# Will this change to a Trainium2 kernel pass its check?

The kernel runs 3 model parts in a row (beit, qwen317, starcoder3) on the 8 cores of one Trainium2 chip. It is written with Tile and Bass and kept as a source tree under src/, which a build step joins into one file. The check builds it, runs it in the instruction-level simulator with the race detector on, and compares the outputs with a reference. The source before the change passes.

## The change

~~~diff
--- a/src/order/qwen.py
+++ b/src/order/qwen.py
@@ -19,9 +19,7 @@
     at = q_qkv.turn(k, at, 0)
     at = b_mlp.down(k, at, 0, 2, turned0, 2, (1,))
     at = q_attn.score(k, at, 0, n)
-    n = at.n
     at = q_qkv.product(k, at, 1, 9)
-    stream.issue(k, star.loads(k, 0, (s.pn, n + 1)), 2)
     n = at.n
     at = q_attn.turn(k, at, 0, u)
     turned1 = at.n
@@ -57,8 +55,10 @@
     return at, done, at.w - 1
 def mlp(k, at, attention_done, beit_down):
     nc, s = k.nc, k.s
-    stream.issue(k, star.loads(k, 1, attention_done), 3)
-    stream.issue(k, star.loads(k, 2, (s.pw, 2 * at.w)), 3)
+    stream.issue(k, qwen.loads(k, 4, ((s.got[13], 16),)), 5)
+    stream.issue(k, star.loads(k, 0, attention_done), 5)
+    stream.issue(k, star.loads(k, 1, None), 5)
+    stream.issue(k, star.loads(k, 2, (s.pw, 2 * at.w)), 5)
     step, turned = [at], []
     def turn(m, made):
         def stage():
@@ -81,9 +81,9 @@
     w = at.w
     for h in range(2):
         q_mlp.block(k, w, w, 1, 0, h, 14)
-    stream.issue(k, star.loads(k, 3, (s.pw, 2 * w + 2)), 4)
-    stream.issue(k, star.loads(k, 4, None), 4)
-    stream.issue(k, star.loads(k, 5, (s.pw, 2 * w + 4)), 4)
+    stream.issue(k, star.loads(k, 3, (s.pw, 2 * w + 2)), 6)
+    stream.issue(k, star.loads(k, 4, (s.sent[17], 16)), 6)
+    stream.issue(k, star.loads(k, 5, (s.pw, 2 * w + 4)), 6)
     norm.table(k)
     n = at.n
     step[0] = s_tok.arrive_sum(k, q_tok.leave(k, at, 0, 15), 0, n)
--- a/src/order/start.py
+++ b/src/order/start.py
@@ -23,6 +23,6 @@
     stream.issue(k, qwen.loads(k, 0))
     stream.issue(k, beit.mlp_loads(k))
     stream.issue(k, qwen.loads(k, 1), 4)
-    stream.issue(k, qwen.loads(k, 2), 2)
-    stream.issue(k, qwen.loads(k, 3, ((s.cp, 12), None)), 2)
+    stream.issue(k, qwen.loads(k, 2, ((s.got[30], 16),)), 5)
+    stream.issue(k, qwen.loads(k, 3, ((s.got[9], 16), (s.sent[10], 16), (s.cp, 12))), 6)
 
--- a/src/qwen317/plan.py
+++ b/src/qwen317/plan.py
@@ -37,11 +37,12 @@
         yield "qwgate0", half(0, "gate", 0), gates[1]
     elif part == 2:
         yield "qwgate1", half(0, "gate", 1), gates[0]
+    elif part == 3:
         for h in range(2):
             yield f"qwup{h}", half(1, "up", h), gates[h]
+        yield "qdown0", by_rows(t.qdown_w, ins["qwen317_w_down"], 0), gates[2]
     else:
-        for i in range(2):
-            yield f"qdown{i}", by_rows(t.qdown_w, ins["qwen317_w_down"], i), gates[i]
+        yield "qdown1", by_rows(t.qdown_w, ins["qwen317_w_down"], 1), gates[0]
 def small(k, eng):
     ins, t, sem = k.ins, k.t, k.s.vec2
     for i, n in enumerate(("cos", "sin")):
~~~

## Review

The diff moves the stream.issue call for star.loads part 0, adds one for the new qwen.loads part 4, and changes gates and the last argument of several calls. This look at the changed order file is to show where those calls stand and which steps run between them.

~~~text
$ cat -n src/order/qwen.py | sed -n '1,80p'
1	from src.beit import mlp as b_mlp
2	from src.beit.config import REST
3	from src.common import exchange, norm, stream
4	from src.common.warm import warm
5	from src.qwen317 import attention as q_attn, mlp as q_mlp, plan as qwen, qkv as q_qkv, tokens as q_tok
6	from src.starcoder3 import plan as star, tokens as s_tok
7	def attention(k, at, turned0, turned4):
8	    nc, s = k.nc, k.s
9	    u = at.soft
10	    at = q_qkv.product(k, at, 0, 8)
11	    at = q_qkv.rotate(k, at, 0)
12	    at = b_mlp.down(k, at, 0, 2, turned0, 2, (0,))
13	    b_mlp.table(k)
14	    one = at.n
15	    at = b_mlp.up(k, at, 1, 4)
16	    b_mlp.activate(k, 3, one, turned4)
17	    norm.table(k)
18	    n = at.n
19	    at = q_qkv.turn(k, at, 0)
20	    at = b_mlp.down(k, at, 0, 2, turned0, 2, (1,))
21	    at = q_attn.score(k, at, 0, n)
22	    n = at.n
23	    at = q_qkv.product(k, at, 1, 9)
24	    stream.issue(k, star.loads(k, 0, (s.pn, n + 1)), 2)
25	    n = at.n
26	    at = q_attn.turn(k, at, 0, u)
27	    turned1 = at.n
28	    at = b_mlp.turn(k, at, 3, one)
29	    at = q_attn.mix(k, at, 0, n)
30	    n = at.n - 1
31	    at = q_qkv.rotate(k, at, 1)
32	    for eng in (nc.scalar, nc.vector):
33	        for x in (5, 6):
34	            eng.wait_ge(s.sent[x], 16)
35	    at = q_attn.project(k, at, 0, n, 10)
36	    at = b_mlp.down(k, at, 1, 3, turned1, 2, (0,))
37	    n = at.n
38	    at = q_qkv.turn(k, at, 1)
39	    at = b_mlp.down(k, at, 1, 3, turned1, 2, (1,))
40	    at = q_attn.score(k, at, 1, n)
41	    b_mlp.table(k)
42	    two = at.n
43	    at = b_mlp.up(k, at, 2, 31)
44	    b_mlp.activate(k, 4, two, turned0)
45	    norm.table(k)
46	    at = q_tok.enter_sum(k, at, 0, 10)
47	    n = at.n
48	    at = q_attn.turn(k, at, 1, u + 2)
49	    turned2 = at.n
50	    at = b_mlp.turn(k, at, 4, two)
51	    at = q_tok.enter_finish(k, at, 0, 13)
52	    at = q_attn.mix(k, at, 1, n)
53	    n = at.n - 1
54	    at = q_attn.project(k, at, 1, n, 11)
55	    done = (s.pw, 2 * at.w)
56	    at = b_mlp.down(k, at, 2, 4, turned2, 30)
57	    return at, done, at.w - 1
58	def mlp(k, at, attention_done, beit_down):
59	    nc, s = k.nc, k.s
60	    stream.issue(k, star.loads(k, 1, attention_done), 3)
61	    stream.issue(k, star.loads(k, 2, (s.pw, 2 * at.w)), 3)
62	    step, turned = [at], []
63	    def turn(m, made):
64	        def stage():
65	            turned.append(step[0].n)
66	            step[0] = q_mlp.turn(k, step[0], m, made, 0)
67	        return stage
68	    w = at.w
69	    for i in range(2):
70	        for h in range(2):
71	            q_mlp.block(k, w + i, w, 0, i, h, 13, turn(0, w + 1) if i and h else None)
72	            if (i, h) == (0, 0):
73	                step[0] = q_tok.enter_sum(k, step[0], 1, 11)
74	            if (i, h) == (0, 1):
75	                norm.table(k)
76	                step[0] = q_tok.enter_finish(k, step[0], 1, 14)
77	    at = q_mlp.down(k, step[0]._replace(w=w + 2), 0, w + 1, turned[0], 10)
78	    q_attn.send(k, 15, 0, (at.w - 2, at.w - 1))
79	    nc.gpsimd.wait_ge(s.got[15], 16)
80	    b_mlp.send(k, 12, REST, [beit_down])
~~~

Line 24 issues star.loads part 0 inside attention, line 60 part 1 behind attention_done, and n of line 22 is used at line 24 before line 25 resets it. From the plan.py hunk of the diff: which tiles and gates belong to qwen.loads parts 2 to 4?

~~~text
$ cat -n src/qwen317/plan.py | sed -n '1,62p'
1	from src.common import arena
2	from src.common.arena import stack
3	from src.common.stream import by_features, by_rows
4	from src.common.types import BF, F32
5	VECTORS = ("qwen317_g_a", "qwen317_g_m", "starcoder3_g_m", "starcoder3_b_m")
6	STARTS = (0, 16, 32, 56, 80)
7	A = arena.ACTS
8	ROWS = [
9	    *stack(4_160, 0, 9, ("qvec", [128, 80], BF), ("qvecf", [128, 80], F32), ("qms", [128, 2, 3], F32), ("qy", [128, 32, 16], BF)),
10	    *stack(arena.QWEN_W, 0, 3, ("qqkv_w", [128, 16, 512], BF), ("qo_w", [128, 2, 2048], BF)),
11	    *stack(arena.QWEN_W + 24_576, 0, 5, ("qgu_w", [128, 2, 16, 768], BF)),
12	    *stack(arena.QWEN_W + 73_728, 1, 5, ("qdown_w", [128, 6, 2048], BF)),
13	    *stack(arena.BEIT_W, 3, 3, ("qn", [128, 3, 128], F32), ("qsw", [128, 3, 128], F32), ("qv", [128, 3, 128], F32),
14	           ("qkt", [128, 3, 256], BF), ("qp", [128, 4, 256], BF)),
15	    *stack(A, 3, 3, ("qrot", [128, 2, 384], BF), ("qval", [128, 2, 128], BF), ("qpts", [128, 2, 512], BF), ("qmix", [128, 2, 256], BF)),
16	    *stack(arena.QWEN_W + 93_184, 0, 0, ("qgs", [128, 2, 2, 128], F32)),
17	    *stack(A + 62_720, 0, 3, ("qcg", [128, 2, 3, 128], F32), ("qsg", [128, 2, 3, 128], F32), ("qcs", [128, 2, 2, 64], BF), ("qg", [128, 2, 128], BF)),
18	    *stack(A + 62_720, 5, 9, ("qrows", [33, 3072], BF)),
19	    *stack(6_144, 2, 3, ("qz", [128, 256, 8], BF)),
20	    *stack(A + 42_752, 4, 5, ("qhall", [128, 256, 16], BF)),
21	    *stack(A + 50_944, 2, 5, ("qhs", [128, 32, 16], BF), ("qzs", [128, 32, 8], BF)),
22	    *stack(A + 52_480, 2, 6, ("qx", [128, 32, 16], F32)),
23	    *stack(A + 16_384, 3, 6, ("qgot", [128, 2, 2048], BF)),
24	    *stack(A + 30_720, 3, 6, ("qpart0", [128, 2048], BF)),
25	    *stack(A + 6_144, 3, 6, ("qpart1", [128, 2048], BF)),
26	    *stack(arena.BEIT_W, 5, 5, ("qact", [128, 2, 768], F32), ("qhr", [128, 2, 768], BF), ("qhidt", [128, 2, 768], BF)),
27	]
28	def loads(k, part, gates=(None, None)):
29	    ins, t = k.ins, k.t
30	    half = lambda i, n, h: by_features(t.qgu_w[:, i, 8 * h:8 * h + 8, :], ins[f"qwen317_w_{n}"], h)
31	    if part == 0:
32	        for n, a, b in (("q", 0, 256), ("k", 256, 384), ("v", 384, 512)):
33	            w = ins[f"qwen317_w_{n}"].rearrange("(h p j) n -> h p j n", p=128, j=8)
34	            yield f"qw{n}", [(t.qqkv_w[:, 8 * h:8 * h + 8, a:b], w[h]) for h in range(2)], gates[0]
35	    elif part == 1:
36	        yield "qo_w", by_rows(t.qo_w, ins["qwen317_w_o"], 0) + by_rows(t.qo_w, ins["qwen317_w_o"], 1), gates[0]
37	        yield "qwgate0", half(0, "gate", 0), gates[1]
38	    elif part == 2:
39	        yield "qwgate1", half(0, "gate", 1), gates[0]
40	        for h in range(2):
41	            yield f"qwup{h}", half(1, "up", h), gates[h]
42	    else:
43	        for i in range(2):
44	            yield f"qdown{i}", by_rows(t.qdown_w, ins["qwen317_w_down"], i), gates[i]
45	def small(k, eng):
46	    ins, t, sem = k.ins, k.t, k.s.vec2
47	    for i, n in enumerate(("cos", "sin")):
48	        eng.dma_start(t.qcs[:, i], ins[f"qwen317_{n}"].rearrange("(m t) d -> t m d", t=128)).then_inc(sem, 16)
49	    for i, n in enumerate(("g_qn", "g_kn")):
50	        eng.dma_start(t.qg[:, i], ins[f"qwen317_{n}"][:].unsqueeze(0).to_broadcast([128, 128])).then_inc(sem, 16)
51	def vec(k, name):
52	    i = VECTORS.index(name)
53	    return k.t.qvecf[:, STARTS[i]:STARTS[i + 1]]
54	def part(k, m):
55	    return (k.t.qpart0, k.t.qpart1)[m]
~~~

Lines 28-44 of src/qwen317/plan.py show the tiles: part 2 fills qwgate1 and qwup of qgu_w, part 3 qdown_w; line 12 puts qdown_w at QWEN_W + 73728. Where does src call stream.issue, and where are issue and its gate count defined?

~~~text
$ grep -rnE 'stream\.|def (issue|by_rows|by_features|need|ready|wait)|\bloads\(' src
src/starcoder3/plan.py:24:def loads(k, part, gate):
src/qwen317/plan.py:28:def loads(k, part, gates=(None, None)):
src/common/stream.py:2:def issue(k, loads, depth=LOADS):
src/common/stream.py:18:def by_features(dst, w, h):
src/common/stream.py:21:def by_rows(dst, w, block, to=None):
src/order/qwen.py:24:    stream.issue(k, star.loads(k, 0, (s.pn, n + 1)), 2)
src/order/qwen.py:60:    stream.issue(k, star.loads(k, 1, attention_done), 3)
src/order/qwen.py:61:    stream.issue(k, star.loads(k, 2, (s.pw, 2 * at.w)), 3)
src/order/qwen.py:84:    stream.issue(k, star.loads(k, 3, (s.pw, 2 * w + 2)), 4)
src/order/qwen.py:85:    stream.issue(k, star.loads(k, 4, None), 4)
src/order/qwen.py:86:    stream.issue(k, star.loads(k, 5, (s.pw, 2 * w + 4)), 4)
src/order/start.py:7:    stream.issue(k, beit.loads(k, 0))
src/order/start.py:22:    stream.issue(k, beit.loads(k, 1))
src/order/start.py:23:    stream.issue(k, qwen.loads(k, 0))
src/order/start.py:24:    stream.issue(k, beit.mlp_loads(k))
src/order/start.py:25:    stream.issue(k, qwen.loads(k, 1), 4)
src/order/start.py:26:    stream.issue(k, qwen.loads(k, 2), 2)
src/order/start.py:27:    stream.issue(k, qwen.loads(k, 3, ((s.cp, 12), None)), 2)
src/beit/plan.py:32:def loads(k, part):
src/beit/attention.py:9:def ready(k, turned):
src/build.py:175:    def needs(a, b, seen):  # whether loading a needs b loaded first
~~~

Line 2 of src/common/stream.py defines issue with a depth argument, and lines 26-27 of src/order/start.py hold the old gates. From those hits: what does issue put on which engine, what does depth wait on, and what increments does a load make?

~~~text
$ cat -n src/common/stream.py | sed -n '1,50p'
1	from src.common.sems import LOADS
2	def issue(k, loads, depth=LOADS):
3	    nc, ring = k.nc, k.s.ld
4	    for name, dmas, gate in loads:
5	        if gate is not None:
6	            nc.sync.wait_ge(*gate)
7	        for dst, src in dmas:
8	            i = k.dmas
9	            if i >= depth:
10	                nc.sync.wait_ge(ring[(i - depth) % LOADS], 16 * ((i - depth) // LOADS + 1))
11	            nc.sync.dma_start(dst, src).then_inc(ring[i % LOADS], 16)
12	            k.dmas = i + 1
13	        k.load[name] = (k.dmas - min(len(dmas), LOADS), k.dmas)
14	def landed(k, eng, *names):
15	    for name in names:
16	        for i in range(*k.load[name]):
17	            eng.wait_ge(k.s.ld[i % LOADS], 16 * (i // LOADS + 1))
18	def by_features(dst, w, h):
19	    rows = w.rearrange("(h p j) n -> h j p n", p=128, j=8)
20	    return [(dst[:, j, :], rows[h, j]) for j in range(8)]
21	def by_rows(dst, w, block, to=None):
22	    part = lambda b: slice(1024 * b, 1024 * b + 1024)
23	    rows = w.rearrange("(c p) n -> c p n", p=128)
24	    return [(dst[:, c, part(block if to is None else to)], rows[c, :, part(block)]) for c in range(rows.shape[0])]
~~~

Line 24 of src/starcoder3/plan.py defines star.loads, whose part 0 the diff moves from depth 2 to depth 5 and behind attention_done. Which tiles and bytes do its parts 0 to 5 fill, and at which gates?

~~~text
$ cat -n src/starcoder3/plan.py | sed -n '1,60p'
1	from src.common import arena
2	from src.common.arena import stack
3	from src.common.stream import by_features, by_rows
4	from src.common.types import BF, F32
5	A, Q = arena.ACTS, arena.QWEN_W
6	ROWS = [
7	    *stack(14_848, 0, 9, ("srow", [1, 768], BF)),
8	    *stack(17_664, 0, 9, ("pick", [33, 32], BF)),
9	    *stack(Q, 4, 7, ("sup0_w", [128, 16, 768], BF)),
10	    *stack(arena.BEIT_W + 12_288, 5, 7, ("sup1_w", [128, 8, 768], BF)),
11	    *stack(Q + 24_576, 6, 7, *((f"sdown{i}_w", [128, 6, 1024], BF) for i in range(3))),
12	    *stack(A + 10_240, 5, 6, ("shall0", [128, 128, 24], BF)),
13	    *stack(A + 24_576, 5, 7, ("shall1", [128, 128, 24], BF)),
14	    *stack(A + 37_376, 5, 7, ("sx", [128, 32, 24], F32), ("shs", [128, 32, 24], BF)),
15	    *stack(Q + 86_016, 6, 7, ("shr", [128, 2, 768], BF)),
16	    *stack(A, 7, 7, ("spart", [128, 2, 3072], BF)),
17	    *stack(Q + 61_440, 6, 7, ("shidt", [128, 2, 768], BF)),
18	    *stack(A + 42_752, 7, 7, ("srows", [16, 6, 1024], BF)),
19	    *stack(Q + 73_728, 7, 7, ("sgot", [128, 2, 3072], BF)),
20	    *stack(arena.BEIT_W, 7, 7, *((f"sout{i}", [128, 1024 * n], BF) for i, n in enumerate((1, 2, 1, 1, 1)))),
21	]
22	PIECES = ((0, 1, 27), (1, 3, 28), (3, 4, 29), (4, 5, 32), (5, 6, 33))
23	UNDER_OUT = ("qact", "qhr", "qhidt", "qn", "qsw", "qv", "qkt", "qp", "bqkv_w", "bo_w", "bup_w", "bdown_w", "sup1_w")
24	def loads(k, part, gate):
25	    up, t = k.ins["starcoder3_w_up"], k.t
26	    if part < 2:
27	        chunks = [d for h in range(2) for d in by_features(t.sup0_w[:, 8 * h:8 * h + 8, :], up, h)]
28	        yield f"sup{part}", (chunks[:10], chunks[10:])[part], gate
29	    elif part == 2:
30	        yield "sup2", by_features(t.sup1_w, up, 2), gate
31	        yield "sbias", [(t.qrows[32:33, :], k.ins["starcoder3_b_down"][:].unsqueeze(0))], None
32	    else:
33	        i = part - 3
34	        yield f"sdown{i}", by_rows(getattr(t, f"sdown{i}_w"), k.ins["starcoder3_w_down"], i, 0), gate
35	def up_weight(k, j, cols):
36	    return k.t.sup0_w[:, j, cols] if j < 16 else k.t.sup1_w[:, j - 16, cols]
~~~

src/common/stream.py lines 4-13 put gates, ring waits and starts on sync in issue order; a DMA start with i >= depth waits for the DMA depth earlier. src/starcoder3/plan.py line 9 puts sup0_w at Q from phase 4, line 10 sup1_w. What is LOADS, what are the arena bases, and who signals and waits on cp, got, sent 9, 10, 13, 17, 30?

~~~text
$ grep -rnE 'LOADS =|QWEN_W =|BEIT_W =|ACTS =|ACTS, |s\.cp\b|\b(got|sent)\[|def send|s\.got|s\.sent' src
src/starcoder3/tokens.py:31:            nc.tensor.wait_ge(s.got[x_in], 16)
src/starcoder3/mlp.py:13:        nc.tensor.wait_ge(s.got[x], 16)
src/starcoder3/plan.py:5:A, Q = arena.ACTS, arena.QWEN_W
src/qwen317/tokens.py:24:    nc.tensor.wait_ge(s.got[x], 16)
src/qwen317/tokens.py:41:    nc.tensor.wait_ge(s.got[x_in], 16)
src/qwen317/tables.py:8:    last.then_inc(s.cp, 1)
src/qwen317/tables.py:9:    nc.gpsimd.wait_ge(s.cp, 11)
src/qwen317/tables.py:18:    last.then_inc(s.cp, 1)
src/qwen317/mlp.py:12:        nc.tensor.wait_ge(s.got[x], 16)
src/qwen317/mlp.py:42:                     lambda c, cols: t.qdown_w[:, c, base + cols.start:base + cols.stop], 6, part(k, m)[:, base:base + 1024], ((s.sent[sent], 16),),
src/qwen317/attention.py:11:    nc.tensor.wait_ge(s.cp, 6)
src/qwen317/attention.py:59:def send(k, x, m, ends):
src/qwen317/qkv.py:8:    nc.tensor.wait_ge(s.got[x], 16)
src/qwen317/qkv.py:31:    nc.vector.wait_ge(s.cp, 12)
src/schedule.py:16:        done |= {(k.s.got[24], 16): [getattr(t, n)[:] for n in star_plan.UNDER_OUT]}
src/schedule.py:17:        done |= {(k.s.got[19 + i], first.LANDED): [k.y[i][:, :]] for i in range(2)}
src/schedule.py:18:        done |= {(k.s.got[x], first.LANDED): [getattr(t, f"sout{i}")[:]] for i, (_, _, x) in enumerate(star_plan.PIECES)}
src/schedule.py:36:        nc.gpsimd.wait_ge(s.sent[x], first.SENT if x in (19, 20, 27, 28, 29, 32, 33) else 16)
src/common/first.py:9:def send(k, sends):
src/common/first.py:19:            g.remote_dma(place(rank), source, remote_sem=s.got[x], local_sem=s.sent[x], pid=first.pnc, routing_id=arm.pa.rid, dma_engine_mask=ENGINES)
src/common/first.py:21:                g.sem_inc(s.got[x], LANDED)
src/common/arena.py:4:FIXED, BEIT_W, ACTS, QWEN_W = 0, 18_432, 43_008, 113_664
src/common/consts.py:14:        nc.gpsimd.memset(m[:], value).then_inc(s.cp, 1)
src/common/consts.py:15:        nc.gpsimd.wait_ge(s.cp, 2 * i + 1)
src/common/consts.py:18:        ).then_inc(s.cp, 1)
src/common/consts.py:27:    nc.vector.wait_ge(s.cp, 2)
src/common/exchange.py:3:        out, in_, remote_sem=k.s.got[x], local_sem=k.s.sent[x], rearrange="R (S p) m f -> S (R p) m f", sizes={"p": 16})
src/common/exchange.py:6:        out, in_, remote_sem=k.s.got[x], local_sem=k.s.sent[x], repeat="R p m f -> S p m R f")
src/common/sems.py:2:LOADS = 10
src/order/qwen.py:34:            eng.wait_ge(s.sent[x], 16)
src/order/qwen.py:79:    nc.gpsimd.wait_ge(s.got[15], 16)
src/order/qwen.py:96:    nc.gpsimd.wait_ge(s.sent[12], 16)
src/order/start.py:13:    nc.tensor.wait_ge(s.cp, 2)
src/order/start.py:27:    stream.issue(k, qwen.loads(k, 3, ((s.cp, 12), None)), 2)
src/order/star.py:29:            eng.wait_ge(s.sent[x], 16)
src/order/star.py:66:    nc.gpsimd.wait_ge(s.sent[26], 16)
src/order/front.py:40:        eng.wait_ge(s.cp, 8)
src/beit/mlp.py:17:        nc.tensor.wait_ge(k.s.got[x], 16)
src/beit/mlp.py:33:    nc.tensor.wait_ge(s.got[x], 16)
src/beit/mlp.py:53:                 tiles_of(k, "bpart", (m,))[:, 0, :], ((k.s.sent[sent], 16),), halves)
(53 lines in all)
~~~

LOADS is 10 (src/common/sems.py line 2), QWEN_W is 113_664 (arena.py line 4). The grep did not show the senders of 9, 10, 13, 17 and 30. From the third hunk on star.loads part 4: what is called after lines 78-86 of src/order/qwen.py, and does any argument there name exchange 17 or 16?

~~~text
$ cat -n src/order/qwen.py | sed -n '78,125p'
78	    q_attn.send(k, 15, 0, (at.w - 2, at.w - 1))
79	    nc.gpsimd.wait_ge(s.got[15], 16)
80	    b_mlp.send(k, 12, REST, [beit_down])
81	    w = at.w
82	    for h in range(2):
83	        q_mlp.block(k, w, w, 1, 0, h, 14)
84	    stream.issue(k, star.loads(k, 3, (s.pw, 2 * w + 2)), 4)
85	    stream.issue(k, star.loads(k, 4, None), 4)
86	    stream.issue(k, star.loads(k, 5, (s.pw, 2 * w + 4)), 4)
87	    norm.table(k)
88	    n = at.n
89	    step[0] = s_tok.arrive_sum(k, q_tok.leave(k, at, 0, 15), 0, n)
90	    def center():
91	        step[0] = s_tok.arrive_center(k, step[0], 0)
92	    q_mlp.block(k, w + 1, w, 1, 1, 0, 14, center)
93	    step[0] = s_tok.arrive_finish(k, step[0], 0, 17)
94	    q_mlp.block(k, w + 1, w, 1, 1, 1, 14, turn(1, w + 1))
95	    at = q_mlp.down(k, step[0]._replace(w=w + 2), 1, w + 1, turned[1], 11)
96	    nc.gpsimd.wait_ge(s.sent[12], 16)
97	    q_attn.send(k, 16, 1, (at.w - 2, at.w - 1))
98	    nc.gpsimd.wait_ge(s.pw, 2 * at.w)
99	    exchange.grant(k, 1)
100	    return at
~~~

Lines 12 and 42 of the qwen317/mlp.py grep result wait for got[x] and sent[sent] on or beside the MLP products. Reading that file: which loads does block wait for, which exchange guards qdown_w's use, and what order of weights does it need?

~~~text
$ cat -n src/qwen317/mlp.py | sed -n '1,50p'
1	from src.common import project
2	from src.common.arena import wide
3	from src.common.matmul import accumulate, accumulate_begin
4	from src.common.stream import landed
5	from src.common.types import AF, OP
6	from src.qwen317.plan import part
7	def block(k, w, w_gate, m, i, h, x, between=None):
8	    nc, s, t = k.nc, k.s, k.t
9	    a, b = (0, 512, 768)[h:h + 2]
10	    bank, cols = wide(k, w)[:, a:b], slice(a, b)
11	    if h == 0:
12	        nc.tensor.wait_ge(s.got[x], 16)
13	        landed(k, nc.tensor, *(("qwgate0", "qwgate1"), ("qwup0", "qwup1"))[i])
14	        nc.tensor.wait_ge(s.fw[w % 2], 2 * (w // 2))
15	    left, right = lambda j: t.qhall[:, m * 128:m * 128 + 128, j], lambda j: t.qgu_w[:, i, j, cols]
16	    if between is not None:
17	        accumulate_begin(k, bank, left, right, 8)
18	        between()
19	    accumulate(k, bank, left, right, 16, first=8 * (between is not None)).then_inc(s.pw, 1)
20	    if i == 0:
21	        nc.scalar.wait_ge(s.pw, 2 * w + 1 + h)
22	        nc.scalar.activation(t.qact[:, m, cols], bank, AF.Silu).then_inc(s.fw[w % 2], 1)
23	    else:
24	        nc.vector.wait_ge(s.fw[w_gate % 2], 2 * (w_gate // 2) + 2)
25	        nc.vector.wait_ge(s.pw, 2 * w + 1 + h)
26	        nc.vector.tensor_tensor(t.qhr[:, m, cols], t.qact[:, m, cols], bank, op=OP.mult).then_inc(s.fw[w % 2], 1)
27	def turn(k, at, m, made, piece):
28	    project.turn(k, at.n, k.t.qhr[:, m, :], (range(4), range(4, 6))[piece], k.t.qhidt[:, m, :], (k.s.fw[made % 2], 2 * (made // 2) + 1 + piece))
29	    return at._replace(n=at.n + 1)
30	def down(k, at, m, made, turned, sent):
31	    nc, s, t = k.nc, k.s, k.t
32	    step = [at]
33	    def rest():
34	        n = step[0].n
35	        step[0] = turn(k, step[0], m, made, 1)
36	        nc.tensor.wait_ge(s.fn[n % 4], n // 4 + 1)
37	    nc.tensor.wait_ge(s.fn[turned % 4], turned // 4 + 1)
38	    for i in range(2):
39	        base = 1024 * i
40	        landed(k, nc.tensor, f"qdown{i}")
41	        project.down(k, at.w + i, lambda c: t.qhidt[:, m, c * 128:c * 128 + 128],
42	                     lambda c, cols: t.qdown_w[:, c, base + cols.start:base + cols.stop], 6, part(k, m)[:, base:base + 1024], ((s.sent[sent], 16),),
43	                     early=4 * (i == 0), between=rest)
44	    return step[0]._replace(w=at.w + 2)
~~~

Lines 81-94 of src/order/qwen.py pass 17 to arrive_finish; block adds one pw per half, so pw 2w+2 ends the readers of qgu[:,0]. From stream.py line 6, whose waits sit on sync: which other lines use sync, any clear or barrier, or name exchanges 30, 17, 13, 10, 9?

~~~text
$ grep -rnE 'sync|clear|barrier|\.dmas|, (30|17|13|10|9|8)[,)]|\((30|17|13|10|9),|leave\(|q_attn\.send|landed\(' src
src/starcoder3/tokens.py:26:def leave(k, at, m, i, x_in):
src/starcoder3/mlp.py:14:        landed(k, nc.tensor, "sup0", "sup1", "sup2")
src/starcoder3/mlp.py:31:        landed(k, nc.tensor, f"sdown{i}")
src/starcoder3/plan.py:7:    *stack(14_848, 0, 9, ("srow", [1, 768], BF)),
src/starcoder3/plan.py:8:    *stack(17_664, 0, 9, ("pick", [33, 32], BF)),
src/starcoder3/plan.py:10:    *stack(arena.BEIT_W + 12_288, 5, 7, ("sup1_w", [128, 8, 768], BF)),
src/qwen317/tokens.py:9:    at = b_mlp.leave(k, at, (x_in,), (LAST[m],), place)
src/qwen317/tokens.py:38:def leave(k, at, m, x_in):
src/qwen317/mlp.py:13:        landed(k, nc.tensor, *(("qwgate0", "qwgate1"), ("qwup0", "qwup1"))[i])
src/qwen317/mlp.py:17:        accumulate_begin(k, bank, left, right, 8)
src/qwen317/mlp.py:40:        landed(k, nc.tensor, f"qdown{i}")
src/qwen317/plan.py:9:    *stack(4_160, 0, 9, ("qvec", [128, 80], BF), ("qvecf", [128, 80], F32), ("qms", [128, 2, 3], F32), ("qy", [128, 32, 16], BF)),
src/qwen317/plan.py:18:    *stack(A + 62_720, 5, 9, ("qrows", [33, 3072], BF)),
src/qwen317/attention.py:48:    landed(k, nc.tensor, "qo_w")
src/qwen317/qkv.py:9:    nc.tensor.wait_ge(s.gd, 8)
src/qwen317/qkv.py:11:    accumulate(k, narrow(k, n), lambda j: t.qz[:, m * 128:m * 128 + 128, j], lambda j: t.qqkv_w[:, j, :], 8).then_inc(s.pn, 1)
src/schedule.py:27:        with tc.If(nc.sync.partition_id() == 0):
src/schedule.py:29:                nc.sync.dma_start(outs[i][:, :], k.y[i][:, :])
src/schedule.py:32:                nc.sync.dma_start(outs[2][row:row + 128, col:col + 1024 * (b - a)], getattr(t, f"sout{i}")[:])
src/common/stream.py:6:            nc.sync.wait_ge(*gate)
src/common/stream.py:8:            i = k.dmas
src/common/stream.py:10:                nc.sync.wait_ge(ring[(i - depth) % LOADS], 16 * ((i - depth) // LOADS + 1))
src/common/stream.py:11:            nc.sync.dma_start(dst, src).then_inc(ring[i % LOADS], 16)
src/common/stream.py:12:            k.dmas = i + 1
src/common/stream.py:13:        k.load[name] = (k.dmas - min(len(dmas), LOADS), k.dmas)
src/common/stream.py:14:def landed(k, eng, *names):
src/common/consts.py:4:    0, 0, 9, ("ident", [128, 128], BF), ("flip", [128, 128], BF), ("mask", [128, 128], BF), ("sel", [128, 16], BF),
src/common/consts.py:6:) + stack(13_824, 0, 9, ("zeros", [128, 512], BF))
src/common/matmul.py:25:            h, j = divmod(c, 8)
src/order/qwen.py:10:    at = q_qkv.product(k, at, 0, 8)
src/order/qwen.py:23:    at = q_qkv.product(k, at, 1, 9)
src/order/qwen.py:35:    at = q_attn.project(k, at, 0, n, 10)
src/order/qwen.py:46:    at = q_tok.enter_sum(k, at, 0, 10)
src/order/qwen.py:51:    at = q_tok.enter_finish(k, at, 0, 13)
src/order/qwen.py:56:    at = b_mlp.down(k, at, 2, 4, turned2, 30)
src/order/qwen.py:71:            q_mlp.block(k, w + i, w, 0, i, h, 13, turn(0, w + 1) if i and h else None)
src/order/qwen.py:77:    at = q_mlp.down(k, step[0]._replace(w=w + 2), 0, w + 1, turned[0], 10)
src/order/qwen.py:78:    q_attn.send(k, 15, 0, (at.w - 2, at.w - 1))
src/order/qwen.py:89:    step[0] = s_tok.arrive_sum(k, q_tok.leave(k, at, 0, 15), 0, n)
src/order/qwen.py:93:    step[0] = s_tok.arrive_finish(k, step[0], 0, 17)
(83 lines in all)
~~~

The grep shows sync in stream.py and schedule.py 27-32, with no clear; tensor's qwen317/mlp.py line 40 waits for qdown. At 6 then 5, part 4's first start does not wait on qdown0's first ring slot, which its fifth start reuses. What do the library and its detector say of dma order and semaphore counts?

~~~text
$ grep -rnE '[Ss]emaphore race|(same|one|per) (queue|ring).*(order|FIFO)|FIFO|semaphore.*(race|ambig|unordered|order)|race.*semaphore' docs
(library or docs, not printed)
~~~

The docs grep pointed to docs/trainium-docs/engines/05-dma-engines.md lines 131, 147 and 425, on DMA order and completion increments. Do those lines order the completion counts of two DMAs started on sync that share a ring slot?

~~~text
$ cat -n docs/trainium-docs/engines/05-dma-engines.md | sed -n '125,165p'
(library or docs, not printed)
~~~

The diff puts sync behind got[30] before qwgate1, and src/beit/mlp.py line 53 of the earlier grep waits on sent[sent] ahead of a write of bpart. In that file, what do send, leave, up and down do on which engine, and does any of them need a later load?

~~~text
$ cat -n src/beit/mlp.py | sed -n '1,80p'
1	from src.beit import residual
2	from src.beit.config import EPS, WIDTH
3	from src.beit.plan import tiles_of, vec
4	from src.common import exchange, norm, project
5	from src.common.arena import narrow
6	from src.common.evac import by_dve
7	from src.common.matmul import accumulate, fold
8	from src.common.stream import landed
9	from src.common.types import AF
10	def table(k):
11	    k.nc.scalar.preload_act_table_set("gelu_apprx_tanh_and_others")
12	def own(k, tiles):
13	    return slice(16 * tiles[0], 16 * tiles[-1] + 16)
14	def enter_sum(k, at, x_in, tiles, place):
15	    nc, t, n, o = k.nc, k.t, at.n, own(k, tiles)
16	    for x in x_in:
17	        nc.tensor.wait_ge(k.s.got[x], 16)
18	    sums = fold(k, n, [tiles_of(k, "bgot", (m,))[:, 0, :] for m in tiles], 8)
19	    at = residual.add(k, at._replace(n=n + 1), n, sums, "ls_a", o.start, o.stop, t.bxt[:, o, :], place)
20	    return norm.ln_sum(k, at, t.bxt[:, o, :], place)
21	def enter_center(k, at, tiles, place, step=None):
22	    return norm.ln_center(k, at, k.t.bxt[:, own(k, tiles), :], WIDTH, place, step)
23	def enter_finish(k, at, tiles, place, step=None):
24	    o = own(k, tiles)
25	    at = norm.ln_finish(k, at, vec(k, "g_m"), vec(k, "b_m"), WIDTH, EPS, k.t.bhs[:, o, :], place, step)
26	    return residual.add_bias(k, at, o.start, o.stop), at.dve
27	def gather(k, x, tiles, step):
28	    k.nc.gpsimd.wait_ge(k.s.nd, step)
29	    exchange.gather(k, x, tiles_of(k, "bhall", tiles).rearrange("p (m r t) c -> p m r (t c)", r=8, t=16),
30	                    k.t.bhs[:, own(k, tiles), :].rearrange("p (m t) c -> p m (t c)", t=16))
31	def up(k, at, m, x):
32	    nc, s, t, n = k.nc, k.s, k.t, at.n
33	    nc.tensor.wait_ge(s.got[x], 16)
34	    landed(k, nc.tensor, "bup_w")
35	    nc.tensor.wait_ge(s.fn[n % 4], n // 4)
36	    accumulate(k, narrow(k, n), lambda j: tiles_of(k, "bhall", (m,))[:, :, j], lambda j: t.bup_w[:, j, :], 8, t.brow[:]).then_inc(s.pn, 1)
37	    return at._replace(n=n + 1)
38	def activate(k, i, n, after=None):
39	    nc, s = k.nc, k.s
40	    if after is not None:
41	        nc.scalar.wait_ge(s.pn, after + 1)
42	    nc.scalar.wait_ge(s.pn, n + 1)
43	    nc.scalar.activation(k.t.bhr[:, i % 2, :], narrow(k, n), AF.Gelu_apprx_tanh).then_inc(s.fn[n % 4], 1)
44	def turn(k, at, i, made, copy=by_dve):
45	    project.turn(k, at.n, k.t.bhr[:, i % 2, :], range(4), k.t.bhidt[:, i % 2, :], (k.s.fn[made % 4], made // 4 + 1), copy)
46	    return at._replace(n=at.n + 1)
47	def down(k, at, m, i, turned, sent, halves=(0, 1)):
48	    t = k.t
49	    if 0 in halves:
50	        landed(k, k.nc.tensor, "bdown_w")
51	        k.nc.tensor.wait_ge(k.s.fn[turned % 4], turned // 4 + 1)
52	    project.down(k, at.w, lambda c: t.bhidt[:, i % 2, c * 128:c * 128 + 128], lambda c, cols: t.bdown_w[:, c, cols], 4,
53	                 tiles_of(k, "bpart", (m,))[:, 0, :], ((k.s.sent[sent], 16),), halves)
54	    return at._replace(w=at.w + (1 in halves))
55	def send(k, x, tiles, ends):
56	    for w in ends:
57	        k.nc.gpsimd.wait_ge(k.s.fw[w % 2], 2 * (w // 2) + 2)
58	    exchange.scatter(k, x, tiles_of(k, "bgot" if tiles[0] >= 3 else "blate", tiles), tiles_of(k, "bpart", tiles))
59	def leave(k, at, x_in, tiles, place):
60	    t, n, o = k.t, at.n, own(k, tiles)
61	    for x in x_in:
62	        k.nc.tensor.wait_ge(k.s.got[x], 16)
63	    got = tiles_of(k, "bgot" if tiles[0] >= 3 else "blate", tiles)
64	    sums = fold(k, n, [got[:, i, :] for i in range(len(tiles))], 8)
65	    return residual.add(k, at._replace(n=n + 1), n, sums, "ls_m", o.start, o.stop, t.by[:, o, :], place)
~~~

Docs lines 147-152 say two DMAs in flight on one semaphore can satisfy a wait early; line 131 says that a completion increment lands after every earlier write from the same SDMA engine. beit/mlp.py waits in down for sent[sent]; up and down name bup_w and bdown_w. The senders of 9, 10, 13, 17 and 30 were not opened. Does the changed kernel pass the check?

## Verdict

1. Change: sync gates qwgate1, up and down loads on got, sent and cp; sup0 chunks 0-9 move behind attention_done; depths become 5 and 6. 2. Memory, sup0_w: it covers qqkv_w and qo_w (Q to Q+24576). Before, chunks 0-9 waited on pn after product 1; now on pw 2*at.w of line 55, which follows both project calls. Closed. 3. sdown0, sdown1, sdown2 cover the halves gate0, gate1 and up0 of qgu_w. pw 2w+2 and 2w+4 still follow the readers of qgu_w, the matmuls called in block lines 17 and 19; sent[17] is only a later gate. Closed. 4. qdown_w over qgs: cp 12 stays ahead of both halves by sync order. Likely closed; tables.py was not opened in full. 5. Blocking: got[9] is awaited by tensor at line 23, sent[30] is the wait in b_mlp.down at line 56, got[10] precedes the MLP, got[13] is awaited by block, and qdown1 is consumed after it. The gates on 30 and 10 are got[30] and sent[10], whose senders and waiters were not traced. None is seen to need a load behind its gate. The senders were not read, so this is likely rather than proved. 6. Heaviest: ring reuse where depth falls from 6 to 5. The first qdown0 slot is reused by the fifth start of qdown1 without a sync wait on it. The old source has that shape from 10 to 4 and 4 to 2 and passes, but that does not close it. It stays open, weighed as harmless.

Forecast: passes.

## The check

~~~text
tile_stack_beit_qwen317_starcoder3.py: 40 modules, 1470 lines
Relative error of output 0 in the simulator: 3.404e-03
Relative error of output 1 in the simulator: 4.942e-03
Relative error of output 2 in the simulator: 5.508e-03
1 passed
~~~

## What the pass rests on

The changed kernel passed, with relative errors of at most 5.508e-03 in the three outputs. The patch takes the gate from star.loads part 0; part 1 has None as gate in the change and so rests on it. Does anything else order sup0_w's writes after the reads of qo_w by the project call at line 54?

In mlp of src/order/qwen.py, attention_done is the pw count after the last attention projection. It holds back all of sup0_w: part 1 has no gate of its own and follows on sync. Chunks 10 to 15 start at byte 15,360 (10 times 768 times 2) from Q and reach over qo_w, which starts at byte 16,384. Without the wait, got[13] and the ring waits remain, and enter_finish, which is passed 13, is called before that projection. The writes should then be unordered with tensor's reads of qo_w.

~~~diff
--- a/src/order/qwen.py
+++ b/src/order/qwen.py
@@ -56,7 +56,7 @@
 def mlp(k, at, attention_done, beit_down):
     nc, s = k.nc, k.s
     stream.issue(k, qwen.loads(k, 4, ((s.got[13], 16),)), 5)
-    stream.issue(k, star.loads(k, 0, attention_done), 5)
+    stream.issue(k, star.loads(k, 0, None), 5)
     stream.issue(k, star.loads(k, 1, None), 5)
     stream.issue(k, star.loads(k, 2, (s.pw, 2 * at.w)), 5)
     step, turned = [at], []
~~~

The check fails with a data race (RaceCondition) between a sync load of sup0_w and tensor's reads of qo_w in the second attention projection; the build itself goes through.

~~~text
tile_stack_beit_qwen317_starcoder3.py: 40 modules, 1470 lines
E   concourse.bass_interp.WorkerRaceCondition: Worker process crashed during simulation: 1 (exit code 1), 2 (exit code 1), 3 (exit code 1), 4 (exit code 1), 5 (exit code 1), 6 (exit code 1), 7 (exit code 1), 8 (exit code 1)
E   Worker 1 raised bass_rust.RaceCondition: Single-core race (core 0)
E   WRITE(timed_kernel/sup0_w_181) without proper synchronization with prior op READ(timed_kernel/qo_w_150) which is PE instruction #536, but this WRITE is only synchronized with PE instructions through #531. The current op is SDMA packets on HWDGE queue of SP (qSPDynamicHW) engines 0,1,2,3,4,5,6,7,8,9,10,11,12,13,14,15 (#87 on engine 0).
E   Prior Instruction I-1900 :  PE Matmult wait:S[fw0]>=16 out=[dt.float32@psum_set:[[4096, 128], [1, 512]]] in=[dt.bfloat16@timed_kernel/qo_w_150_set:[[4096, 128], [1, 512]], dt.bfloat16@timed_kernel/qmix_161_set+256:[[512, 128], [1, 128]]] start_tensor_calc=True stop_tensor_calc=False tile_size=(128, 128) tile_position=(0, 0)  layer=timed_kernel
E   Current Instruction I-1974 :  SP DMACopy wait:S[ld2]>=144 out=[dt.bfloat16@timed_kernel/sup0_w_181_set+7680:[[12288, 128], [1, 768]]] in=[dt.bfloat16@starcoder3_w_up_set+787968:[[6144, 128], [1, 768]]] queue=qSPDynamicHW mode=Copy oob_is_err=True cce_op=AluOpType.bypass single_packet=False ant_dge_precooked=True  update:S[ld7]+=16 layer=timed_kernel
E   Prior READ AP: PhysicalAccessPattern(ap=[[4096, 128], [1, 512]], offset=0, dtype=dt.bfloat16, dynamic_ap_info=None, memref='timed_kernel/qo_w_150', memsetref='timed_kernel/qo_w_150_set', shape_register=None, bass_ap=None)
E   Current WRITE AP: PhysicalAccessPattern(ap=[[12288, 128], [1, 768]], offset=7680, dtype=dt.bfloat16, dynamic_ap_info=None, memref='timed_kernel/sup0_w_181', memsetref='timed_kernel/sup0_w_181_set', shape_register=None, bass_ap=None)
E   Shadow view of prior READ:881
E   Shadow view of current WRITE:1053
E   Prior Instruction Traceback:
E     File "test_sim_stack_beit_qwen317_starcoder3.py", line 1161, in test_tile_stack_beit_qwen317_starcoder3
E       _rtest()
E     File "test_sim_stack_beit_qwen317_starcoder3.py", line 867, in test_tile_stack_beit_qwen317_starcoder3
E       _ret = tile_stack_beit_qwen317_starcoder3_kernel(tc, ins, outs)
E     File "src/main.py:14, in tile_stack_beit_qwen317_starcoder3_kernel
E       schedule__run(tc, ins, outs)
E     File "src/schedule.py:23, in schedule__run
E       at, *before = order_qwen__attention(k, at, *turned)
E     File "src/order/qwen.py:52, in order_qwen__attention
E       at = qwen317_attention__project(k, at, 1, n, 11)
E     File "src/qwen317/attention.py:53, in qwen317_attention__project
E       common_project__down(k, w + i, lambda e: t.qmix[:, m, e * 128:e * 128 + 128],
E     File "src/common/project.py:19, in common_project__down
E       common_matmul__accumulate(k, common_arena__wide(k, w)[:, cols], left, lambda c: right(c, cols), n, first=early).then_inc(s.pw, 1)
E     File "src/common/matmul.py:5, in common_matmul__accumulate
E       last = nc.tensor.matmul(out, left(j), right(j), start=j == 0, stop=j == n - 1 and row is None)
E   Current Instruction Traceback:
E     File "test_sim_stack_beit_qwen317_starcoder3.py", line 1161, in test_tile_stack_beit_qwen317_starcoder3
E       _rtest()
E     File "test_sim_stack_beit_qwen317_starcoder3.py", line 867, in test_tile_stack_beit_qwen317_starcoder3
E       _ret = tile_stack_beit_qwen317_starcoder3_kernel(tc, ins, outs)
E     File "src/main.py:14, in tile_stack_beit_qwen317_starcoder3_kernel
E       schedule__run(tc, ins, outs)
E     File "src/schedule.py:24, in schedule__run
E       at = order_qwen__mlp(k, at, *before)
E     File "src/order/qwen.py:60, in order_qwen__mlp
E       common_stream__issue(k, starcoder3_plan__loads(k, 1, None), 5)
E     File "src/common/stream.py:11, in common_stream__issue
E       nc.sync.dma_start(dst, src).then_inc(ring[i % common_sems__LOADS], 16)
E   caused by RuntimeError: in instruction I-1974: OpDebugInfo(OpDebugInfoData { op_name: None, tensorizer_id: None, filename: Some("tile_stack_beit_qwen317_starcoder3.py"), lineno: Some(77), bass_funcname: Some("common_stream__issue"), kernel_name: Some("test_tile_stack_beit_qwen317_starcoder3:timed_kernel"), 
E   (The other workers' errors are in this exception's `raised`, and on stderr.)
1 failed
~~~

## Why

In the changed src/order/qwen.py, sync waits for attention_done, the pw count 2 * at.w taken after the second q_attn.project, before it starts star.loads part 0. Part 1 has no gate and follows on sync. Its chunks of sup0_w reach over qo_w, which that projection reads on the tensor engine. With the gate the check passed; with None in its place, RaceCondition named a part 1 write of sup0_w against a qo_w read by PE instruction #536. The runs do not isolate the new got and sent gates, the cp wait or the ring-slot reuse where depth falls from 6 to 5. In these runs, the part 1 loads of sup0_w held with the attention_done wait ahead of them on sync, and raced with the projection's qo_w reads once it was gone.

Read before the verdict: src/order/qwen.py:1-80, src/qwen317/plan.py:1-62, src/common/stream.py:1-50, src/starcoder3/plan.py:1-60, src/order/qwen.py:78-125, src/qwen317/mlp.py:1-50, docs/trainium-docs/engines/05-dma-engines.md:125-165, src/beit/mlp.py:1-80.
